# Will this change to a Trainium2 kernel pass its check?

The kernel runs 3 model parts in a row (nomic, lumina, bloom560) on the 8 cores of one Trainium2 chip. It is written with Tile and Bass and kept as a source tree under src/, which a build step joins into one file. The check builds it, runs it in the instruction-level simulator with the race detector on, and compares the outputs with a reference. The source before the change passes.

## The change

~~~diff
--- a/src/bloom560/cache.py
+++ b/src/bloom560/cache.py
@@ -39,4 +39,7 @@
         for h in range(HEADS):
             pe.transpose(env, t[h * 64 : (h + 1) * 64, c, :], env.stream.take("b.k")[:, b, h, c, :])
     pe.copy(env, "act" if b % 2 else "dve", keys(env, b), t[:])
+def spare(env):
+    k, v = (env.stream.take(n)[:].rearrange("p b h c e -> p (b h c e)") for n in ("b.k", "b.v"))
+    return [x.rearrange("p (o c) -> p o c", o=8) for x in (k[:, 0:4096], k[:, 4096:8192], v[:, 0:4096])]
 
--- a/src/bloom560/chain.py
+++ b/src/bloom560/chain.py
@@ -1,6 +1,6 @@
 from src.bloom560 import attend, ffn, norm, qkv, tokens
 from src.bloom560.config import B_A, B_M, G_A, G_M
-def steps(env, first):
+def steps(env, block):
     state = {}
     def center(x, x_bf):
         state["c"] = norm.center(env, x, x_bf)
@@ -10,9 +10,8 @@
         state["x_bf"] = ffn.project(env)
     x = lambda: env.sb("b.x")[:]
     return [
-        lambda: tokens.gate_up(env, first("gate"), first("up")),
-        lambda: tokens.partial(env, first("down")),
-        None,
+        lambda: tokens.gate_up(env, block("gate"), block("up")),
+        lambda: tokens.partial(env, block("down")),
         None,
         None,
         lambda: (tokens.finish(env), center(x(), x())),
@@ -23,7 +22,6 @@
         None,
         lambda: attend.flip(env),
         lambda: attend.values(env),
-        None,
         None,
         None,
         project,
--- a/src/bloom560/plan.py
+++ b/src/bloom560/plan.py
@@ -9,8 +9,8 @@
 def buffers():
     wide = [P, KC, B]
     return [
-        Buffer("b.k", [P, B, HEADS, C, 64], BF, L_ATT, L_FFN),
-        Buffer("b.v", [P, B, HEADS, C, 64], BF, L_ATT, L_FFN),
+        Buffer("b.k", [P, B, HEADS, C, 64], BF, L_ATT, L_OUT),
+        Buffer("b.v", [P, B, HEADS, C, 64], BF, L_ATT, L_OUT),
         Buffer("b.rows", [VECS, P], BF, L_ATT, L_FFN),
         Buffer("b.vec", [P, VECS], F32, L_ATT, L_OUT),
         Buffer("b.slope", [ROWS, 1], BF, L_ATT, L_FFN),
@@ -57,5 +57,5 @@
     wo = [Load(f"b.wo{i}", [P, 4, KC * P], BF, [(lambda t: t[:], rows_of(ins["bloom560_w_o"])[:, 4 * i : 4 * i + 4])]) for i in range(2)]
     up = Load("b.up", [P, KC, HIDDEN], BF, [(lambda t: t[:], rows_of(ins["bloom560_w_up"]))])
     down = Load("b.down", [P, HIDDEN // P, KC * P], BF, [(lambda t: t[:], rows_of(ins["bloom560_w_down"]))])
-    return [(3, wqkv), (6, wo[0]), (6, wo[1]), (7, up), (7, down)]
+    return [(2, wqkv), (3, wo[0]), (3, wo[1]), (4, up), (4, down)]
 
--- a/src/bloom560/tokens.py
+++ b/src/bloom560/tokens.py
@@ -9,7 +9,7 @@
     t = env.ps(plan.XT, [P, KC, B], F32, "b.xt")
     for k in range(KC):
         nc.tensor.transpose(t[:, k, :], x1[0:B, k * P : (k + 1) * P], ident[0:B, 0:B])
-    pe.copy(env, "act", msg[:].rearrange("p (k b) -> p k b", b=B), env.sb("l.hT")[:, :, 0:B])
+    pe.copy(env, "act", msg[:].rearrange("p (k b) -> p k b", b=B), env.sb("l.hT")[:, 0, :, 0:B])
     pe.copy(env, "act", env.sb("b.x1own")[:].rearrange("p (k b) -> p k b", b=B), t[:])
     p = "R p c -> S p R c"
     env.exchange.gather((env.sb("b.msgs")[:], msg[:], p), (env.sb("b.x1s")[:], env.sb("b.x1own")[:], p), stream="bloom")
--- a/src/common/exchange.py
+++ b/src/common/exchange.py
@@ -1,18 +1,53 @@
-from src.common.types import EVERYONE
+from concourse import mybir
+from concourse.libnrt import PhysicalAddress, get_dma_mask_from_physical, logical_to_physical_core_id
+from concourse.replica_groups import get_hbm_peer
+from src.common.types import CORES, EVERYONE
+POOL = [mybir.EngineType.Pool]
+ARMS = 256
+def core_of(arm, rank):
+    logical = arm.logical - arm.logical % CORES + rank
+    to = PhysicalAddress.from_phys(logical_to_physical_core_id(logical, arm.node_id_4, trn_type="TRN2"))
+    return to, get_dma_mask_from_physical(arm.pa.phys, to.phys)
 class Exchange:
     def __init__(self, env):
-        self.env, self.tc = env, env.tc
+        self.env, self.tc, self.serial = env, env.tc, 0
+    def _quiet(self, tile, quiet):
+        if quiet:
+            self.env.stream.hold_next(tile)
+    def _open(self, outs, stream):
+        return self.tc.collective(replica_groups=EVERYONE, shared_outs=outs, sems=1, stream=stream)
     def _send(self, moves, how, stream=None, quiet=False):
-        if quiet:
-            self.env.stream.hold_next(moves[0][0])
-        with self.tc.collective(replica_groups=EVERYONE, shared_outs=[d for d, _, _ in moves], sems=1, stream=stream) as cc:
-            (sem,) = cc.sems
+        outs = [d for d, _, _ in moves]
+        self._quiet(outs[0], quiet)
+        with self._open(outs, stream) as cc:
             total = 0
             for dst, src, pattern in moves:
-                total += cc.remote_dma_broadcast_einops(dst, src, remote_sem=sem, **{how: pattern})
-            cc.wait_inc(sem, total, acquire=[d for d, _, _ in moves])
+                total += cc.remote_dma_broadcast_einops(dst, src, remote_sem=cc.sems[0], **{how: pattern})
+            cc.wait_inc(cc.sems[0], total, acquire=outs)
     def gather(self, *moves, **how):
         self._send(moves, "repeat", **how)
     def scatter(self, *moves, **how):
         self._send(moves, "rearrange", **how)
+    def _alone(self):
+        self.serial += 1
+        return f"alone{self.serial}"
+    def swap(self, dst, src, quiet=False):
+        self._quiet(dst, quiet)
+        with self._open([dst], self._alone()) as cc:
+            for arm in self.tc.SwitchCoreId(POOL, n=ARMS // 2):
+                peer = get_hbm_peer(arm.pa)
+                cc.remote_dma(
+                    dst, src, remote_sem=cc.sems[0], pid=peer.peer_pid, routing_id=peer.peer_routing_id, dma_engine_mask=peer.peer_dma_mask
+                )
+            cc.wait_inc(cc.sems[0], 16, acquire=[dst])
+    def to_first(self, slots, src):
+        whole = [s for s in slots]
+        with self._open(whole, self._alone()) as cc:
+            for arm in self.tc.SwitchCoreId(POOL, n=ARMS):
+                rank = arm.logical % CORES
+                first, mask = core_of(arm, 0)
+                cc.remote_dma(slots[rank], src, remote_sem=cc.sems[0], pid=first.pnc, routing_id=first.rid, dma_engine_mask=mask)
+                if rank == 0:
+                    masks = [get_dma_mask_from_physical(core_of(arm, r)[0].phys, first.phys) for r in range(CORES)]
+                    cc.wait_inc(cc.sems[0], sum(m.bit_count() for m in masks), acquire=whole)
 
--- a/src/lumina/config.py
+++ b/src/lumina/config.py
@@ -2,6 +2,6 @@
 HEADS = 3
 NT, NR = 8, 8
 KC, KZ = 12, 6
-BLOCK = 512
+BLOCK, BLOCKS = 512, 4
 MODS = 6
 
--- a/src/lumina/ffn.py
+++ b/src/lumina/ffn.py
@@ -1,46 +1,48 @@
 from src.common import glu, pe
-from src.common.types import BF, F32, P
+from src.common.types import ALU, BF, F32, P
 from src.lumina import plan
-from src.lumina.config import BLOCK, HIDDEN, KC
-N = HIDDEN // BLOCK
-def product(env, b, name, role):
+from src.lumina.config import BLOCKS, D, KC
+OWN, OTHER = 0, 1
+def product(env, b, half, name, role):
     w, hT = env.stream.take(f"l.{name}{b}"), env.sb("l.hT")
-    t = env.ps(role, [P, BLOCK], F32, f"l.{name}")
-    pe.accumulate(env, t[:], [(hT[:, k, :], w[:, k, :]) for k in range(KC)])
+    t = env.ps(role, [P, 2, 2, P], F32, f"l.{name}")
+    for j in range(2):
+        at = (2 * half + j) * P
+        pe.accumulate(env, t[:, j], [(w[:, k, at : at + P], hT[:, :, k, :]) for k in range(KC)])
     return t
-def flip(env, b, hid):
-    t = env.ps(plan.HIDT, [P, 4, P], BF, "l.hidt")
-    for j in range(4):
-        pe.transpose(env, t[:, j, :], hid[:, j * P : (j + 1) * P])
-    hidT = env.arena.next("l.hidT")
-    pe.copy(env, "dve", hidT[:], t[:])
-    return hidT
-def down(env, b, hidT, y):
-    w = env.stream.take(f"l.down{b}")
-    order = [(k, j) for k in range(4) for j in range(3)] if b < N - 1 else [(k, j) for j in range(3) for k in range(4)]
+def down(env, b, hidT, whose):
+    w, y, acc = env.stream.take(f"l.down{b}"), env.ps(plan.DOWN, [P, 3, 512], F32, "l.down"), env.arena.one("l.acc", whose)
+    order = [(k, j) for k in range(4) for j in range(3)] if b < BLOCKS - 1 else [(k, j) for j in range(3) for k in range(4)]
     for k, j in order:
-        kk = 4 * b + k
-        env.nc.tensor.matmul(y[:, j, :], lhsT=hidT[:, k, :], rhs=w[:, k, j * 512 : (j + 1) * 512], start=kk == 0, stop=kk == 4 * N - 1)
+        env.nc.tensor.matmul(y[:, j, :], lhsT=hidT[:, k, whose, :], rhs=w[:, k, j * 512 : (j + 1) * 512], start=k == 0, stop=k == 3)
+    flat = y[:].rearrange("p a b -> p (a b)")
+    if b == 0:
+        pe.copy(env, "act", acc[:], flat)
+    elif b < BLOCKS - 1:
+        env.nc.vector.tensor_tensor(out=acc[:], in0=acc[:], in1=flat, op=ALU.add)
+    elif whose == OTHER:
+        env.nc.vector.tensor_tensor(out=env.sb("l.give")[:], in0=acc[:], in1=flat, op=ALU.add)
+        env.exchange.swap(env.sb("l.got")[:], env.sb("l.give")[:])
+    return y
 def run(env, beside):
-    y = env.ps(plan.DOWN, [P, 3, 512], F32, "l.down")
-    for b in range(N + 1):
-        if b < N:
-            gate = product(env, b, "gate", plan.GATE)
+    last = None
+    for b in range(BLOCKS + 1):
+        hidT = env.arena.next("l.hidT") if b < BLOCKS else None
+        for half in range(2):
+            if b < BLOCKS:
+                gate = product(env, b, half, "gate", plan.GATE)
+                beside()
+                up = product(env, b, half, "up", plan.UP)
+                glu.gated(env, hidT[:, 2 * half : 2 * half + 2], gate[:], up[:], env.arena.next("l.th")[:], env.arena.next("l.tmp")[:])
+                beside()
             if b:
-                env.stream.done(f"l.gate{b}")
-            beside()
-            up = product(env, b, "up", plan.UP)
-            if b:
-                env.stream.done(f"l.up{b}")
-            hid = env.arena.next("l.hid")
-            glu.gated(env, hid[:], gate[:], up[:], env.arena.next("l.th")[:], env.arena.next("l.tmp")[:])
-            beside()
-        if b:
-            down(env, b - 1, hidT, y)
-            if b > 1:
-                env.stream.done(f"l.down{b - 1}")
-            beside()
-        if b < N:
-            hidT = flip(env, b, hid)
+                y = down(env, b - 1, last, (OTHER, OWN)[half])
+                beside()
+        if 0 < b < BLOCKS:
+            env.stream.done(f"l.gate{b}")
+            env.stream.done(f"l.up{b}")
+        if b > 1:
+            env.stream.done(f"l.down{b - 1}")
+        last = hidT
     return y
 
--- a/src/lumina/finish.py
+++ b/src/lumina/finish.py
@@ -1,14 +1,19 @@
-from src.common.types import ALU, BF, P
+from src.common.types import ALU, CORES
 from src.lumina.config import D
 W = D // 3
-def finish(env, ff):
-    v, y, x1, mod5 = env.nc.vector, env.sb("l.y"), env.sb("l.x1"), env.stream.take("l.mod5")
+def prepare(env):
+    v, acc, mod5 = env.nc.vector, env.arena.one("l.acc", 0), env.stream.take("l.mod5")
+    v.tensor_tensor(out=acc[:], in0=acc[:], in1=env.sb("l.got")[:], op=ALU.add)
+    v.tensor_tensor(out=acc[:], in0=acc[:], in1=mod5[:], op=ALU.mult)
+    v.tensor_tensor(out=acc[:], in0=acc[:], in1=env.sb("l.x1")[:], op=ALU.add)
+def finish(env, ff, spare):
+    v, y, acc, mod5 = env.nc.vector, env.sb("l.y"), env.arena.one("l.acc", 0), env.stream.take("l.mod5")
     for j in range(3):
         cols, t = slice(j * W, (j + 1) * W), env.arena.next("l.lnf")
         v.tensor_tensor(out=t[:], in0=ff[:, j, :], in1=mod5[:, cols], op=ALU.mult)
-        v.tensor_tensor(out=y[:, cols], in0=t[:], in1=x1[:, cols], op=ALU.add)
-        a = env.stream.take(f"l.all{j}")
-        env.exchange.gather((a[:], y[:, cols], "R p c -> S p R c"))
+        v.tensor_tensor(out=y[:, cols], in0=t[:], in1=acc[:, cols], op=ALU.add)
+        a = spare[j]
+        env.exchange.to_first([a[:, r, :] for r in range(CORES)], y[:, cols])
         for h in range(2):
             out = env.outs[1][512 * h : 512 * (h + 1), cols].rearrange("(o j) c -> j o c", j=64)
             env.nc.sync.dma_start(out=out, in_=a[64 * h : 64 * h + 64])
--- a/src/lumina/mix.py
+++ b/src/lumina/mix.py
@@ -39,5 +39,6 @@
         for k in range(KC // 2):
             at = (i * KC // 2 + k) * P
             pe.transpose(env, ps[:, k, :], h[:, at : at + P])
-        pe.copy(env, "act" if i else "dve", env.sb("l.hT")[:, i * KC // 2 : (i + 1) * KC // 2, :], ps[:])
+        pe.copy(env, "act" if i else "dve", env.sb("l.hT")[:, 0, i * KC // 2 : (i + 1) * KC // 2, :], ps[:])
+    env.exchange.swap(env.sb("l.hT")[:, 1], env.sb("l.hT")[:, 0])
 
--- a/src/lumina/plan.py
+++ b/src/lumina/plan.py
@@ -4,13 +4,13 @@
 from src.common.stages import L_ATT, L_FFN, L_MIX, L_OUT, L_QKV, N_FFN, N_LOAD, N_MIX, N_OUT
 from src.common.stream import Load
 from src.common.types import BF, F32, P
-from src.lumina.config import BLOCK, D, HEADS, HIDDEN, KC, KZ, MODS, NR, NT
+from src.lumina.config import BLOCK, BLOCKS, D, HEADS, HIDDEN, KC, KZ, MODS, NR, NT
 COND, MOD, BIAS, WIDE, WARM = (7, 1, 1), (0, 1, 1), (4, 2, 1), (6, 1, 1), (5, 1, 1)
 QKV, TR0 = (0, 2, 2), (6, 1, 2)
 ATT = {"s0": ((0, 1, 3), (3, 1, 3)), "s": ((0, 1, 1), (1, 1, 1)), "st": (2, 2, 2), "pv": (6, 2, 1), "tr": (0, 1, 1), "tr0": TR0}
 MIXT = (6, 1, 2)
 PROJ, ROWT = (0, 3, 1), (3, 1, 2)
-GATE, UP, HIDT, DOWN = (0, 1, 1), (1, 1, 1), (2, 1, 1), (3, 3, 1)
+GATE, UP, DOWN = (0, 1, 1), (1, 1, 1), (2, 3, 1)
 def buffers(last):
     w = 3 * HEADS * 64
     return attention.buffers("l.", NT, NR, HEADS, L_QKV, L_ATT) + [
@@ -42,11 +42,13 @@
         Buffer("l.h", [P, D], BF, L_MIX, L_MIX),
         Buffer("l.ln", [P, D], F32, L_MIX, L_MIX),
         Buffer("l.lnf", [P, D // 3], F32, L_OUT, L_OUT, copies=2),
-        Buffer("l.hT", [P, KC, P], BF, L_MIX, L_FFN),
-        Buffer("l.hid", [P, BLOCK], BF, L_FFN, L_FFN, copies=2),
-        Buffer("l.hidT", [P, BLOCK // P, P], BF, L_FFN, L_FFN, copies=2),
-        Buffer("l.th", [P, BLOCK], BF, L_FFN, L_FFN, copies=2),
-        Buffer("l.tmp", [P, BLOCK], F32, L_FFN, L_FFN, copies=2),
+        Buffer("l.hT", [P, 2, KC, P], BF, L_ATT, L_FFN),
+        Buffer("l.hidT", [P, BLOCK // P, 2, P], BF, L_FFN, L_FFN, copies=2),
+        Buffer("l.th", [P, 2, 2, P], BF, L_FFN, L_FFN, copies=2),
+        Buffer("l.tmp", [P, 2, 2, P], F32, L_FFN, L_FFN, copies=2),
+        Buffer("l.acc", [P, D], F32, L_FFN, L_OUT, copies=2),
+        Buffer("l.give", [P, D], BF, L_FFN, L_OUT),
+        Buffer("l.got", [P, D], BF, L_ATT, L_OUT),
         Buffer("l.y", [P, D], BF, L_OUT, last),
     ]
 def chunks(w, row, n):
@@ -59,7 +61,7 @@
         parts.append((lambda t, i=i: t[:, :, i * 192 : (i + 1) * 192], chunks(ins["lumina_w_" + n], 0, KC)))
     return out + [Load("l.wqkv", [P, KC, 3 * HEADS * 64], BF, parts)]
 def block_loads(env, i):
-    at = ((env.pid + i) % (HIDDEN // BLOCK)) * BLOCK
+    at = (env.pid % 2) * (HIDDEN // 2) + ((env.pid // 2 + i) % BLOCKS) * BLOCK
     out = []
     for n in ("gate", "up"):
         src = env.ins["lumina_w_" + n][:, bass.ds(at, BLOCK)].rearrange("(k p) c -> p k c", p=P)
@@ -76,16 +78,14 @@
     flat = mods[:, :].rearrange("(m c) p -> m (c p)", m=MODS)
     wide = [(lambda t, m=m: t[:, m - 2, :], flat[m, :].partition_broadcast(P)) for m in range(2, 5)]
     wide = [Load("l.wide", [P, 3, D], BF, wide, buffer="l.wide"), Load("l.mod5", [P, D], BF, [(lambda t: t[:], flat[5, :].partition_broadcast(P))], buffer="l.mod5")]
-    blocks = [block_loads(env, i) for i in range(HIDDEN // BLOCK)]
+    blocks = [block_loads(env, i) for i in range(BLOCKS)]
     use = blocks[0][0:2] + blocks[1][0:2] + blocks[0][2:]
     for i in range(2, len(blocks)):
         use += blocks[i][0:2] + blocks[i - 1][2:]
     use += blocks[-1][2:]
     use[4:4] = cache + wide
     for i, ld in beside:
-        at = use.index(blocks[i][1])
+        at = use.index(blocks[i][0]) if i < BLOCKS else use.index(blocks[-1][2])
         use[at:at] = [ld]
     return mods, out + use
-def last_loads():
-    return [Load(f"l.all{j}", [P, 8, D // 3], BF, []) for j in range(3)]
 
--- a/src/nomic/ffn.py
+++ b/src/nomic/ffn.py
@@ -20,7 +20,8 @@
     return y
 def up_extra(env, q):
     hT, hid = env.sb("n.hxT"), env.sb("n.hidx")
-    ps = [env.ps(role, [P, 2 * N, EXTRA], F32, tag) for role, tag in ((plan.X_GATE, "n.xgate"), (plan.X_UP, "n.xup"))]
+    roles = plan.X_LATE if q else plan.X_EARLY
+    ps = [env.ps(role, [P, 2 * N, EXTRA], F32, tag) for role, tag in zip(roles, ("n.xgate", "n.xup"))]
     for b in (2 * q, 2 * q + 1):
         w = env.stream.take(f"n.gu{b}")
         for i in range(2):
--- a/src/nomic/plan.py
+++ b/src/nomic/plan.py
@@ -10,7 +10,7 @@
 PROJ_MAIN, PROJ_EXTRA, ROWT, SHARE = (0, 2, 1), (7, 1, 1), (2, 1, 1), (6, 1, 1)
 GATE, UP, DOWN_MAIN = (0, 1, 2), (2, 1, 2), (4, 2, 1)
 ZT = (6, 1, 1)
-X_GATE, X_UP, X_DOWN = (0, 1, 2), (2, 1, 2), (4, 1, 1)
+X_EARLY, X_LATE, X_DOWN = ((6, 1, 1), (7, 1, 1)), ((0, 1, 2), (2, 1, 2)), (4, 1, 1)
 WO_PAD = 1536
 def buffers():
     seg = [segments.HEIGHT, D // segments.PARTS]
@@ -37,7 +37,7 @@
         Buffer("n.hT", [P, KC, MAIN], BF, N_MIX, N_FFN),
         Buffer("n.hxT", [P, KC, EXTRA], BF, N_FFN, L_QKV),
         Buffer("n.hid", [P, HIDDEN // P, MAIN], BF, N_FFN, N_FFN),
-        Buffer("n.hidx", [P, HIDDEN // P, EXTRA], BF, N_OUT, L_QKV),
+        Buffer("n.hidx", [P, HIDDEN // P, EXTRA], BF, N_FFN, L_QKV),
         Buffer("n.th", [P, 3, MAIN], BF, N_FFN, L_QKV, copies=2),
         Buffer("n.tmp", [P, 3, MAIN], F32, N_FFN, L_QKV, copies=2),
         Buffer("n.ym", [P, D], BF, N_OUT, L_MIX),
--- a/src/schedule.py
+++ b/src/schedule.py
@@ -28,7 +28,7 @@
 from src.nomic.config import HEADS, NR, NT
 LIMIT = 206 * 1024
 BY_HAND = {mybir.EngineType.PE, mybir.EngineType.DVE, mybir.EngineType.Activation}
-RING = 112 * 1024
+RING = 96 * 1024
 def run(env):
     with ExitStack() as stack:
         buffers = consts.buffers(LAST) + small.buffers(LAST) + segments.buffers(LAST) + attention.shared(HEADS, nconfig.ROWS, lconfig.ROWS, L_ATT) + [Buffer("ring", [P, RING // 2], BF, 0, LAST)]
@@ -47,7 +47,7 @@
         fold.tables_start(env)
         make_identity(env.nc, env.sb("l.identf")[:])
         env.mods, rest = lplan.loads(env, bplan.cache_loads(ins), bplan.loads(ins))
-        loads = lplan.early_loads(ins) + nplan.loads(ins) + rest + lplan.last_loads()
+        loads = lplan.early_loads(ins) + nplan.loads(ins) + rest
         env.stream = Stream(env, loads, "ring")
         env.stream.pump()
         with env.tc.manual_schedule(engines=BY_HAND):
@@ -71,7 +71,7 @@
         beside_nomic(env, b)
     rows.main_norm(env, nffn.down(env), env.sb("n.hm")[:], env.sb("n.ym")[:], 2)
     nfinish.hand_over(env, lconfig.EPS, env.sb("l.z"))
-    for q in range(4):
+    for q in range(1, 4):
         nffn.up_extra(env, q)
     y = nffn.down_extra(env)
     pe.warm(env, nplan.WARM, 14, "n.warm")
@@ -86,6 +86,7 @@
         nmix.flip_extra(env)
     if b == 4:
         modulate.widen(env, env.mods)
+        nffn.up_extra(env, 0)
 def lumina(env):
     att = attention.Attention(env, "l.", lconfig.NT, lconfig.NR, lconfig.HEADS, lplan.ATT, env.sb("l.mix"), 4)
     lqkv.run(env, att)
@@ -102,8 +103,8 @@
     tokens.send(env)
     feed_forward(env)
 def feed_forward(env):
-    steps = [None, None] + chain.steps(env, lambda n: env.stream.take(f"l.{n}0"))
-    last_use = {3: ("l.gate0", "l.up0"), 5: ("l.down0",)}
+    steps = [None] * 3 + chain.steps(env, lambda n: env.stream.take(f"l.{n}0"))
+    last_use = {4: ("l.gate0", "l.up0"), 10: ("l.down0",)}
     made = 0
     def beside():
         nonlocal made
@@ -114,7 +115,8 @@
             made += 1
             for n in last_use.get(made, ()):
                 env.stream.done(n)
-    lfinish.finish(env, lffn.run(env, beside))
+    y = lffn.run(env, beside)
+    lfinish.finish(env, y, cache.spare(env))
     while made < len(steps):
         beside()
 
~~~

## Review

This look asks which files make up src/ and which of them hold the stream, arena, exchange and schedule code that the change leans on.

~~~text
$ wc -l src/*
    1 src/NAME
   40 src/bloom560/attend.py
   41 src/bloom560/cache.py
   38 src/bloom560/chain.py
    5 src/bloom560/config.py
   54 src/bloom560/ffn.py
   29 src/bloom560/norm.py
   60 src/bloom560/plan.py
   17 src/bloom560/qkv.py
   36 src/bloom560/tokens.py
  206 src/build.py
   69 src/common/arena.py
  103 src/common/attention.py
   12 src/common/consts.py
    8 src/common/env.py
   17 src/common/exchange.py
    6 src/common/glu.py
   16 src/common/norms.py
    9 src/common/order.py
   19 src/common/pe.py
   16 src/common/rope.py
   12 src/common/rsqrt.py
   27 src/common/segments.py
    7 src/common/small.py
    2 src/common/stages.py
   57 src/common/stream.py
   15 src/common/types.py
    6 src/lumina/config.py
   45 src/lumina/ffn.py
   14 src/lumina/finish.py
   47 src/lumina/fold.py
   42 src/lumina/mix.py
   44 src/lumina/modulate.py
   90 src/lumina/plan.py
   45 src/lumina/qkv.py
   13 src/main.py
    7 src/nomic/config.py
   41 src/nomic/ffn.py
   27 src/nomic/finish.py
   42 src/nomic/load.py
   44 src/nomic/mix.py
   60 src/nomic/plan.py
   34 src/nomic/qkv.py
   20 src/nomic/rows.py
  119 src/schedule.py
 1662 total
~~~

The listing named the files: stream.py has 57 lines, arena.py 69, schedule.py 119. This look asks how the ring stream places loads, when done releases them and what hold_next does for a collective.

~~~text
$ cat -n src/common/stream.py | sed -n '1,57p'
1	from src.common.types import size_of
2	LANES = 10
3	class Load:
4	    def __init__(self, name, shape, dtype, parts, buffer=None, pad=0):
5	        self.name, self.shape, self.dtype, self.parts, self.buffer = name, list(shape), dtype, parts, buffer
6	        self.size = -(-size_of(shape, dtype) // 64) * 64 + pad
7	def place_in_ring(loads, size):
8	    at, laps, spans = 0, [], []
9	    for ld in loads:
10	        if ld.buffer:
11	            spans.append((0, 0))
12	            laps.append((0, []))
13	            continue
14	        if at + ld.size > size:
15	            at = 0
16	        over = [i for i, (a, b) in enumerate(spans) if a < at + ld.size and at < b]
17	        spans.append((at, at + ld.size))
18	        laps.append((at, over))
19	        at += ld.size
20	    return laps
21	class Stream:
22	    def __init__(self, env, loads, ring):
23	        self.env, self.loads, self.ring = env, loads, ring
24	        self.place = place_in_ring(loads, env.arena.plan[ring].total)
25	        self.index = {ld.name: i for i, ld in enumerate(loads)}
26	        self.tiles, self.finished, self.holds, self.allowed, self.issued = {}, set(), {}, set(), 0
27	        self.sems = [env.tc.alloc_semaphore(f"stream{i}") for i in range(LANES)]
28	    def pump(self):
29	        while self.issued < len(self.loads):
30	            ld, (at, over) = self.loads[self.issued], self.place[self.issued]
31	            if (ld.buffer and ld.name not in self.allowed) or any(i not in self.finished for i in over):
32	                return
33	            t = self.env.sb(ld.buffer) if ld.buffer else self.env.arena.bytes_at(self.ring, at, ld.shape, ld.dtype)
34	            if ld.parts:
35	                self._issue(ld, t, self.sems[self.issued % LANES])
36	            self.tiles[ld.name] = t
37	            self.issued += 1
38	    def _issue(self, ld, t, sem):
39	        sp = self.env.nc.sync
40	        with self.env.tc.tile_critical(name=f"stream_{ld.name}".replace(".", "_"), done={(sem, 16 * len(ld.parts)): [t]}):
41	            if ld.name in self.holds:
42	                sp.keepalive_nop([sp.lower_ap(self.holds[ld.name])])
43	            for dst, src in ld.parts:
44	                sp.dma_start(out=dst(t), in_=src).then_inc(sem, 16)
45	    def allow(self, *names):
46	        self.allowed |= set(names)
47	        self.pump()
48	    def hold_next(self, tile):
49	        if self.issued < len(self.loads):
50	            self.holds[self.loads[self.issued].name] = tile
51	    def take(self, name):
52	        assert name in self.tiles, f"{name} is not under way: the ring is at {self.loads[self.issued].name}"
53	        return self.tiles[name]
54	    def done(self, name):
55	        self.finished.add(self.index[name])
56	        self.tiles.pop(name)
57	        self.pump()
~~~

This look asks how the arena assigns offsets to buffers by lifetime and what one, next and the PSUM roles return.

~~~text
$ cat -n src/common/arena.py | sed -n '1,69p'
1	import random
2	from bisect import insort
3	from src.common.types import BANK, size_of
4	ALIGN = 64
5	class Buffer:
6	    def __init__(self, name, shape, dtype, first, last, copies=1):
7	        self.name, self.shape, self.dtype, self.first, self.last, self.copies = name, list(shape), dtype, first, last, copies
8	        self.size = -(-size_of(shape, dtype) // ALIGN) * ALIGN
9	        self.offset = None
10	    @property
11	    def total(self):
12	        return self.size * self.copies
13	    def overlaps(self, other):
14	        return self.first <= other.last and other.first <= self.last
15	def first_fit(order):
16	    placed, top = [], 0
17	    for b in order:
18	        at = 0
19	        for start, p in placed:
20	            if p.overlaps(b):
21	                if at + b.total <= start:
22	                    break
23	                at = max(at, start + p.total)
24	        insort(placed, (at, b), key=lambda x: x[0])
25	        top = max(top, at + b.total)
26	    return top, placed
27	def pack(buffers, limit, tries=300):
28	    rng, best = random.Random(1), None
29	    for i in range(tries):
30	        order = sorted(buffers, key=lambda b: -b.total * (rng.uniform(0.3, 1) if i else 1))
31	        best = min(best or (1 << 30, None), first_fit(order), key=lambda x: x[0])
32	        if best[0] <= limit:
33	            break
34	    assert best[0] <= limit, f"SBUF plan needs {best[0]} bytes of {limit}"
35	    for at, b in best[1]:
36	        b.offset = at
37	    return best[0]
38	class Arena:
39	    def __init__(self, stack, tc, buffers, limit):
40	        self.used = pack(buffers, limit)
41	        self.plan = {b.name: b for b in buffers}
42	        assert len(self.plan) == len(buffers), "two buffers have one name"
43	        self.sbuf = stack.enter_context(tc.sbuf_pool(name="arena", bufs=1))
44	        self.psum = stack.enter_context(tc.psum_pool(name="banks", bufs=1))
45	        self.turn, self.kept, self.serial = {}, {}, 0
46	    def fresh(self, name, copy=0, shape=None, dtype=None):
47	        b = self.plan[name]
48	        self.serial += 1
49	        return self.sbuf.tile(shape or b.shape, dtype or b.dtype, name=f"{name.replace('.', '_')}_{self.serial}", offset=b.offset + copy * b.size)
50	    def one(self, name, copy=0):
51	        if (name, copy) not in self.kept:
52	            self.kept[name, copy] = self.fresh(name, copy)
53	        return self.kept[name, copy]
54	    def next(self, name):
55	        i = self.turn.get(name, 0)
56	        self.turn[name] = (i + 1) % self.plan[name].copies
57	        return self.fresh(name, i)
58	    def bytes_at(self, name, offset, shape, dtype):
59	        b = self.plan[name]
60	        assert offset + size_of(shape, dtype) <= b.total, (name, offset, shape)
61	        self.serial += 1
62	        return self.sbuf.tile(shape, dtype, name=f"{name.replace('.', '_')}_{self.serial}", offset=b.offset + offset)
63	    def bank(self, role, shape, dtype, tag):
64	        first, banks, tiles = role
65	        i = self.turn.get(role, 0)
66	        self.turn[role] = (i + 1) % tiles
67	        assert size_of(shape, dtype) <= banks * BANK, (tag, shape)
68	        self.serial += 1
69	        return self.psum.tile(shape, dtype, name=f"{tag.replace('.', '_')}_{self.serial}", offset=(first + i * banks) * BANK)
~~~

The reads of stream.py and arena.py showed that a load waits in program order for done of the overlapping loads, hold_next puts a keepalive_nop on the tile ahead of the next load, and packing uses stage lifetimes. This look asks how stages and their call order stand in schedule.py.

~~~text
$ cat -n src/schedule.py | sed -n '28,107p'
28	from src.nomic.config import HEADS, NR, NT
29	LIMIT = 206 * 1024
30	BY_HAND = {mybir.EngineType.PE, mybir.EngineType.DVE, mybir.EngineType.Activation}
31	RING = 112 * 1024
32	def run(env):
33	    with ExitStack() as stack:
34	        buffers = consts.buffers(LAST) + small.buffers(LAST) + segments.buffers(LAST) + attention.shared(HEADS, nconfig.ROWS, lconfig.ROWS, L_ATT) + [Buffer("ring", [P, RING // 2], BF, 0, LAST)]
35	        buffers += nplan.buffers() + lplan.buffers(LAST) + bplan.buffers()
36	        env.arena = Arena(stack, env.tc, buffers, LIMIT)
37	        env.pid = env.nc.partition_id()
38	        env.consts = Consts(env)
39	        attention.clear(env)
40	        env.exchange = Exchange(env)
41	        ins = env.ins
42	        att = attention.Attention(env, "n.", NT, NR, HEADS, nplan.ATT, env.sb("n.mix"), NT)
43	        nload.start(env)
44	        segments.start(env)
45	        modulate.start(env)
46	        nload.start_rows(env)
47	        fold.tables_start(env)
48	        make_identity(env.nc, env.sb("l.identf")[:])
49	        env.mods, rest = lplan.loads(env, bplan.cache_loads(ins), bplan.loads(ins))
50	        loads = lplan.early_loads(ins) + nplan.loads(ins) + rest + lplan.last_loads()
51	        env.stream = Stream(env, loads, "ring")
52	        env.stream.pump()
53	        with env.tc.manual_schedule(engines=BY_HAND):
54	            nomic(env, att)
55	            lumina(env)
56	def nomic(env, att):
57	    pe.warm(env, nplan.WARM, 12, "n.warm")
58	    nqkv.run(env, att)
59	    modulate.condition(env)
60	    att.run()
61	    nmix.send(env)
62	    modulate.own_part(env)
63	    fold.tables(env)
64	    fold.prepare(env)
65	    for c in range(lconfig.KZ):
66	        fold.weights(env, c)
67	    pe.warm(env, nplan.WARM, 12, "n.warm")
68	    nmix.project(env, lambda: beside_norm(env))
69	    for b in range(nffn.BLOCKS):
70	        nffn.up(env, b)
71	        beside_nomic(env, b)
72	    rows.main_norm(env, nffn.down(env), env.sb("n.hm")[:], env.sb("n.ym")[:], 2)
73	    nfinish.hand_over(env, lconfig.EPS, env.sb("l.z"))
74	    for q in range(4):
75	        nffn.up_extra(env, q)
76	    y = nffn.down_extra(env)
77	    pe.warm(env, nplan.WARM, 14, "n.warm")
78	    rows.extra_norm(env, y[:], env.sb("n.hx")[:], env.sb("n.yx")[:], 2)
79	def beside_norm(env):
80	    fold.bias(env)
81	    pe.warm(env, nplan.WARM, 6, "n.warm")
82	def beside_nomic(env, b):
83	    if b == 0:
84	        nmix.project_extra(env)
85	    if b == 2:
86	        nmix.flip_extra(env)
87	    if b == 4:
88	        modulate.widen(env, env.mods)
89	def lumina(env):
90	    att = attention.Attention(env, "l.", lconfig.NT, lconfig.NR, lconfig.HEADS, lplan.ATT, env.sb("l.mix"), 4)
91	    lqkv.run(env, att)
92	    env.stream.allow("b.k", "b.v")
93	    cache.start(env)
94	    nfinish.store(env)
95	    att.run()
96	    env.stream.allow("l.wide", "l.mod5")
97	    lmix.send(env)
98	    cache.tables(env)
99	    for b in range(16):
100	        cache.flip_keys(env, b)
101	    lmix.project(env, lambda: pe.warm(env, lplan.WARM, 26, "l.warm"))
102	    tokens.send(env)
103	    feed_forward(env)
104	def feed_forward(env):
105	    steps = [None, None] + chain.steps(env, lambda n: env.stream.take(f"l.{n}0"))
106	    last_use = {3: ("l.gate0", "l.up0"), 5: ("l.down0",)}
107	    made = 0
~~~

The schedule showed feed_forward ahead of its last lines and main stages in order; lines 108 to 119 remain unseen apart from the diff. This look asks where the libraries define the collective, wait_inc, remote_dma and SwitchCoreId.

~~~text
$ grep -rnE 'def (collective|SwitchCoreId|wait_inc|remote_dma|remote_dma_broadcast_einops|get_hbm_peer|tile_critical)\b|class .*(Collective|SwitchCore)|shared_outs' lib/concourse
(library or docs, not printed)
~~~

The grep pointed to tile.py, class at line 603, wait_inc at 727 and remote_dma at 1108. Open hazards: sender readiness for swap, the count 16, bytes of spare slots against b.k and b.v readers, PSUM banks, ring space. This look reads the collective class at line 603 of tile.py.

~~~text
$ cat -n lib/concourse/tile.py | sed -n '603,682p'
(library or docs, not printed)
~~~

This look asks how counts announced in one arm, and outside the arms, are compared by wait_inc.

~~~text
$ cat -n lib/concourse/tile.py | sed -n '683,762p'
(library or docs, not printed)
~~~

Lines 683 to 762 of tile.py showed that a dependent after an arm join waits for the largest announced count, with padding. The change defines prepare in lumina/finish.py but its hunks show no call. This look asks what calls prepare and finish, and where b.k, b.v, l.hT and l.got are read, in the old source.

~~~text
$ grep -rnE 'prepare|lfinish|l\.(got|give|acc)\b|"b\.(k|v)"|"l\.hT"|EVERYONE|^(B|C|HEADS|HIDDEN|BLOCKS|KC|NR|NT|D|VECS|ROWS|G_A|B_A)\b|getattr|beside\(\)' src
src/bloom560/tokens.py:12:    pe.copy(env, "act", msg[:].rearrange("p (k b) -> p k b", b=B), env.sb("l.hT")[:, :, 0:B])
src/bloom560/config.py:1:B, D, PAST, HEADS, HIDDEN, EPS = 16, 1024, 512, 2, 512, 1e-5
src/bloom560/config.py:2:KC = D // 128
src/bloom560/config.py:3:C = PAST // 128
src/bloom560/config.py:4:ROWS = B * HEADS
src/bloom560/config.py:5:G_A, B_A, B_O, G_M, B_M, B_DOWN, B_Q, B_K, B_V, B_UP, VECS = 0, 8, 16, 24, 32, 40, 48, 49, 50, 51, 55
src/bloom560/plan.py:12:        Buffer("b.k", [P, B, HEADS, C, 64], BF, L_ATT, L_FFN),
src/bloom560/plan.py:13:        Buffer("b.v", [P, B, HEADS, C, 64], BF, L_ATT, L_FFN),
src/bloom560/cache.py:35:    return env.stream.take("b.k")[:, b].rearrange("p h c e -> p (h c e)").rearrange("p (c k) -> p c k", c=C)
src/bloom560/cache.py:40:            pe.transpose(env, t[h * 64 : (h + 1) * 64, c, :], env.stream.take("b.k")[:, b, h, c, :])
src/bloom560/attend.py:28:    nc, v, pT, d, mix = env.nc, env.stream.take("b.v"), env.sb("b.pT"), env.sb("b.d"), env.sb("b.mix")
src/schedule.py:15:from src.lumina import finish as lfinish
src/schedule.py:64:    fold.prepare(env)
src/schedule.py:92:    env.stream.allow("b.k", "b.v")
src/schedule.py:108:    def beside():
src/schedule.py:117:    lfinish.finish(env, lffn.run(env, beside))
src/schedule.py:119:        beside()
src/common/exchange.py:1:from src.common.types import EVERYONE
src/common/exchange.py:8:        with self.tc.collective(replica_groups=EVERYONE, shared_outs=[d for d, _, _ in moves], sems=1, stream=stream) as cc:
src/common/types.py:10:EVERYONE = [list(range(CORES))]
src/common/segments.py:3:ROWS, PARTS = 32, 3
src/nomic/mix.py:27:    beside()
src/nomic/config.py:1:ROWS, D, HIDDEN, EPS = 1280, 768, 3072, 1e-5
src/nomic/config.py:2:HEADS, GROUPS = 3, 4
src/nomic/config.py:4:NT, NR = 5, 10
src/nomic/config.py:5:KC = D // 128
src/nomic/ffn.py:5:BLOCKS, N = HIDDEN // BLOCK, BLOCK // P
src/build.py:6:module's names by string (globals(), getattr on a module), assignments to another module's names.
src/build.py:52:            if ours and (n not in self.tree.body or getattr(n, "level", 0)):
src/build.py:85:        at = f"{path_of(self.name)}:{getattr(n, 'lineno', 0)}"
src/build.py:116:            outer = [*a.defaults, *filter(None, a.kw_defaults), *getattr(n, "decorator_list", ())]
src/build.py:117:            outer += [x for x in (*(y.annotation for y in args), getattr(n, "returns", None)) if x]
src/lumina/mix.py:36:    beside()
src/lumina/mix.py:42:        pe.copy(env, "act" if i else "dve", env.sb("l.hT")[:, i * KC // 2 : (i + 1) * KC // 2, :], ps[:])
src/lumina/config.py:1:ROWS, D, HIDDEN, EPS = 1024, 1536, 4096, 1e-6
src/lumina/config.py:2:HEADS = 3
src/lumina/config.py:3:NT, NR = 8, 8
src/lumina/config.py:4:KC, KZ = 12, 6
src/lumina/plan.py:45:        Buffer("l.hT", [P, KC, P], BF, L_MIX, L_FFN),
src/lumina/fold.py:27:def prepare(env):
(44 lines in all)
~~~

The grep showed no call of the new lumina prepare in the old tree: line 64 of schedule.py calls fold.prepare, and l.got has no reader in src/. This look asks whether build.py refuses an unused function or import, which would come before wrong values.

~~~text
$ grep -rnE 'raise|assert|unused|never|def |used|complain|fail' src/build.py
19:def path_of(module):
23:def bound(nodes):
44:    def __init__(self, name):
70:    def resolve(self, name, at):
78:    def edit(self, line, col, old, new):
82:    def visit(self, n, scopes, top):
87:            assert isinstance(n.ctx, ast.Load) and n.lineno == n.end_lineno, f"{at}: not supported"
112:            self.edit(n.lineno, line.index(n.name.encode(), line.index(b"class " if isinstance(n, ast.ClassDef) else b"def ", n.col_offset) + 4), n.name, self.prefix + n.name)
145:    def joined(self):
158:def load(name):
168:def main():
175:    def needs(a, b, seen):  # whether loading a needs b loaded first
181:    def place(name):
~~~

The grep of build.py showed one assert and no check for unused functions or imports, so the uncalled prepare likely does not stop the build. This look asks which chain steps read b.v and how many steps exist against 24 calls of beside in the new lumina ffn.

~~~text
$ cat -n src/bloom560/chain.py | sed -n '1,38p'
1	from src.bloom560 import attend, ffn, norm, qkv, tokens
2	from src.bloom560.config import B_A, B_M, G_A, G_M
3	def steps(env, first):
4	    state = {}
5	    def center(x, x_bf):
6	        state["c"] = norm.center(env, x, x_bf)
7	    def scale(gain, bias):
8	        norm.scale(env, env.sb("b.h")[:], *state["c"], gain, bias)
9	    def project():
10	        state["x_bf"] = ffn.project(env)
11	    x = lambda: env.sb("b.x")[:]
12	    return [
13	        lambda: tokens.gate_up(env, first("gate"), first("up")),
14	        lambda: tokens.partial(env, first("down")),
15	        None,
16	        None,
17	        None,
18	        lambda: (tokens.finish(env), center(x(), x())),
19	        lambda: scale(G_A, B_A),
20	        None,
21	        lambda: qkv.run(env),
22	        lambda: attend.weights(env),
23	        None,
24	        lambda: attend.flip(env),
25	        lambda: attend.values(env),
26	        None,
27	        None,
28	        None,
29	        project,
30	        lambda: center(env.sb("b.x1")[:], state["x_bf"]),
31	        lambda: scale(G_M, B_M),
32	        None,
33	        lambda: ffn.up(env),
34	        lambda: ffn.down(env),
35	        None,
36	        None,
37	        lambda: ffn.finish(env),
38	    ]
~~~

The chain source is printed above: its list of steps holds attend.values ahead of project. This look asks what schedule.py lines 108 to 119 do, since they hold the beside helper and the final steps around finish.

~~~text
$ cat -n src/schedule.py | sed -n '106,119p'
106	    last_use = {3: ("l.gate0", "l.up0"), 5: ("l.down0",)}
107	    made = 0
108	    def beside():
109	        nonlocal made
110	        if made < len(steps):
111	            step = steps[made]
112	            if step:
113	                step()
114	            made += 1
115	            for n in last_use.get(made, ()):
116	                env.stream.done(n)
117	    lfinish.finish(env, lffn.run(env, beside))
118	    while made < len(steps):
119	        beside()
~~~

Chain has 25 entries; minus two None, plus three, gives 26 steps, and attend.values is step 15, ahead of the 24th beside and of the spare slots. This look asks what the early up_extra(env, 0) takes and marks done in nomic/ffn.py.

~~~text
$ cat -n src/nomic/ffn.py | sed -n '1,41p'
1	from src.common import glu, pe, segments
2	from src.common.types import F32, P
3	from src.nomic import plan
4	from src.nomic.config import BLOCK, EXTRA, HIDDEN, KC, MAIN
5	BLOCKS, N = HIDDEN // BLOCK, BLOCK // P
6	def up(env, b):
7	    hT, hid, w = env.sb("n.hT"), env.sb("n.hid"), env.stream.take(f"n.gu{b}")
8	    ps = [env.ps(role, [P, N, MAIN], F32, tag) for role, tag in ((plan.GATE, "n.gate"), (plan.UP, "n.up"))]
9	    for i in range(2):
10	        for j in range(N):
11	            pe.accumulate(env, ps[i][:, j, :], [(w[:, i, k, j * P : (j + 1) * P], hT[:, k, :]) for k in range(KC)])
12	    glu.gated(env, hid[:, b * N : (b + 1) * N, :], ps[0][:], ps[1][:], env.arena.next("n.th")[:], env.arena.next("n.tmp")[:])
13	def down(env):
14	    hid, last = env.sb("n.hid"), HIDDEN // P - 1
15	    y = env.ps(plan.DOWN_MAIN, [MAIN, 2, 512], F32, "n.dm")
16	    for k in range(last + 1):
17	        w = env.stream.take(f"n.down{k // 4}")
18	        for j in range(2):
19	            env.nc.tensor.matmul(y[:, j, 0:384], lhsT=hid[:, k, :], rhs=w[:, k % 4, j * 384 : (j + 1) * 384], start=k == 0, stop=k == last)
20	    return y
21	def up_extra(env, q):
22	    hT, hid = env.sb("n.hxT"), env.sb("n.hidx")
23	    ps = [env.ps(role, [P, 2 * N, EXTRA], F32, tag) for role, tag in ((plan.X_GATE, "n.xgate"), (plan.X_UP, "n.xup"))]
24	    for b in (2 * q, 2 * q + 1):
25	        w = env.stream.take(f"n.gu{b}")
26	        for i in range(2):
27	            for j in range(N):
28	                out = ps[i][:, (b % 2) * N + j, :]
29	                pe.accumulate(env, out, [(w[:, i, k, j * P : (j + 1) * P], hT[:, k, :]) for k in range(KC)])
30	        env.stream.done(f"n.gu{b}")
31	    scratch = [env.arena.next(n)[:].rearrange("p a b -> p (a b)")[:, 0 : 2 * N * EXTRA] for n in ("n.th", "n.tmp")]
32	    th, tmp = (t.rearrange("p (a b) -> p a b", b=EXTRA) for t in scratch)
33	    glu.gated(env, hid[:, 2 * q * N : (2 * q + 2) * N, :], ps[0][:], ps[1][:], th, tmp)
34	def down_extra(env):
35	    hid, n = env.sb("n.hidx"), HIDDEN // P
36	    y = env.ps(plan.X_DOWN, [segments.HEIGHT, 256], F32, "n.dx")
37	    w = [env.stream.take(f"n.down{b}") for b in range(n // 4)]
38	    segments.product(env, y[:], [(hid[:, k, :], w[k // 4][:, k % 4, :]) for k in range(n)], 256)
39	    for b in range(n // 4):
40	        env.stream.done(f"n.down{b}")
41	    return y
~~~

Lines 21 to 33 of nomic/ffn.py take n.gu0 and n.gu1 and then mark them done, after up used both blocks; that order holds, while the n.hxT writer, the packing, the PSUM neighbours and the ring positions stay unread and open. Does the missing call of prepare in lumina/finish.py show as wrong outputs?

## Verdict

1. The change splits the lumina hidden dimension between pair cores: each computes partial sums for its own and the peer's tokens, sends l.give and receives l.got.
2. Before, down accumulated the whole result in PSUM, and finish computed ff times mod5 plus l.x1.
3. Now l.acc copy 0 holds blocks 0 to 2 and PSUM holds block 3. The new finish computes ff times mod5 plus acc. That is right only if prepare first adds l.got, multiplies by mod5 and adds l.x1. The grep over src/ shows only fold.prepare called (schedule.py:64), feed_forward lines 106 to 119 and chain.py lack a call, and no hunk adds one. So l.got and l.x1 are missing and acc is unscaled.
4. Spare slots over b.k and b.v: attend.values is step 15 of 26, run within the 24 beside calls before finish, so program order holds; 16*2*4*64 = 8192 elements fit both slices.
5. Counts: to_first announces in rank 0's arm; joins pad (tile.py:756-760). The mask behind swap's 16 is unread, open.
6. l.gate0 and l.up0 are freed after step 4, l.down0 after step 10, past their last uses. build.py's grep shows no unused-name check.
7. Ring positions in 96 KB, SBUF packing, PSUM neighbours, the n.hxT writer, and which cores' outputs are compared are unread, open. Wrong values weighs most.

Forecast: wrong values.

## The check

~~~text
tile_stack_nomic_lumina_bloom560.py: 43 modules, 1547 lines
Relative error of output 0 in the simulator: 3.608e-03
Relative error of output 1 in the simulator: 1.081e+00
Relative error of output 2 in the simulator: 5.831e-03
E   AssertionError: relative error 1.081007e+00 > 2e-2 in output 1
E   assert 1.081006598283688 < 0.02
1 failed
~~~

## Finding the cause

The run answered that the missing call shows as wrong values: output 1 has relative error 1.081 while outputs 0 and 2 stay below 6e-03. This patch is to find out: does calling prepare between the last product and finish bring output 1 below 2e-2?

The message names output 1, the lumina output that finish in src/lumina/finish.py writes to env.outs[1]. In the changed lumina ffn.py, l.acc copy 0 collects blocks 0 to 2 of the own partial sum, PSUM holds block 3, and swap brings the peer's partial sum into l.got. The changed finish adds acc to ff times mod5, as though acc were already (acc + l.got) * mod5 + l.x1. The function prepare computes exactly this, but feed_forward in src/schedule.py goes from lffn.run straight to lfinish.finish. The peer's half of the hidden dimension and the residual l.x1 are therefore missing, and the sum of blocks 0 to 2 is not scaled by mod5. The change set this off.

~~~diff
--- a/src/schedule.py
+++ b/src/schedule.py
@@ -116,6 +116,7 @@
             for n in last_use.get(made, ()):
                 env.stream.done(n)
     y = lffn.run(env, beside)
+    lfinish.prepare(env)
     lfinish.finish(env, y, cache.spare(env))
     while made < len(steps):
         beside()
~~~

The check likely passes: output 1 falls from 1.081 to below 2e-2, likely near 5e-03, and outputs 0 and 2 keep their errors of 3.608e-03 and 5.831e-03. The open risk is the order of the three added vector operations against the arrival of l.got.

~~~text
tile_stack_nomic_lumina_bloom560.py: 43 modules, 1548 lines
Relative error of output 0 in the simulator: 3.608e-03
Relative error of output 1 in the simulator: 4.293e-03
Relative error of output 2 in the simulator: 5.831e-03
1 passed
~~~

## Why

In the changed src/lumina/finish.py, finish writes l.y as ff times l.mod5 plus l.acc copy 0. It takes that copy to be (acc + l.got) * l.mod5 + l.x1 already, which prepare in the same file computes, but feed_forward in src/schedule.py went from lffn.run to lfinish.finish without calling prepare. The peer's partial sum and l.x1 were therefore absent, and the sum of blocks 0 to 2 was unscaled. The first run gave output 1 a relative error of 1.081; adding the one call brought it to 4.293e-03, with outputs 0 and 2 unchanged. The runs do not measure the three omitted operations apart. Output 1 failed where l.x1 and part of the scaled product were left out of l.y, and held where both were in it whole, before the change and after the patch.

Read before the verdict: src/common/stream.py:1-57, src/common/arena.py:1-69, src/schedule.py:28-107, lib/concourse/tile.py:603-682, lib/concourse/tile.py:683-762, src/bloom560/chain.py:1-38, src/schedule.py:106-119, src/nomic/ffn.py:1-41.
